# Will this change to a Trainium2 kernel pass its check?

The kernel runs 3 model parts in a row (nemotron, olmoe, olmo) on the 8 cores of one Trainium2 chip. It is written with Tile and Bass and kept as a source tree under src/, which a build step joins into one file. The check builds it, runs it in the instruction-level simulator with the race detector on, and compares the outputs with a reference. The source before the change passes.

## The change

~~~diff
--- a/src/common/norms.py
+++ b/src/common/norms.py
@@ -1,6 +1,8 @@
 from src.common.types import ACT
-def rsqrt(p, out, total, scale, eps):
+def rsqrt(p, out, total, scale, eps, section=None):
     n = out.shape[0]
-    p.nc.scalar.activation(out, total, ACT.Ln, scale=scale, bias=p.arena[eps][:n])
-    p.nc.scalar.activation(out, out, ACT.Exp, scale=-0.5)
+    log = p.nc.scalar.activation(out, total, ACT.Ln, scale=scale, bias=p.arena[eps][:n])
+    if section:
+        section.after("act", log)
+    return p.nc.scalar.activation(out, out, ACT.Exp, scale=-0.5)
 
--- /dev/null
+++ b/src/common/pipeline.py
@@ -0,0 +1,32 @@
+class Engines:
+    def __init__(self, tc):
+        nc = tc.nc
+        self.of = {name: tc.alloc_semaphore("pipe_" + name) for name in ("pe", "dve", "act")}
+        self.queue = {"pe": nc.tensor, "dve": nc.vector, "act": nc.scalar}
+class Pipeline:
+    def __init__(self, p, name):
+        self.tc, self.engines, self.name = p.tc, p.engines, name
+    def __enter__(self):
+        self.done, self.count = {}, dict.fromkeys(self.engines.of, 0)
+        self.guard = self.tc.tile_critical(name=self.name, done=self.done)
+        self.guard.__enter__()
+        return self
+    def __exit__(self, *args):
+        return self.guard.__exit__(*args)
+    def signal(self, engine, ins):
+        ins.then_inc(self.engines.of[engine], 1)
+        self.count[engine] += 1
+        return self.count[engine]
+    def wait(self, engine, on, count):
+        self.engines.queue[engine].wait_ge(self.engines.of[on], count)
+    def after(self, engine, ins):
+        self.wait(engine, engine, self.signal(engine, ins))
+    def uses(self, engine, *tiles, count=None):
+        key = (self.engines.of[engine], count or self.count[engine])
+        self.done.setdefault(key, []).extend(tiles)
+    def chain(self, nc, out, pairs):
+        pairs = list(pairs)
+        for i, (lhsT, rhs) in enumerate(pairs):
+            ins = nc.tensor.matmul(out, lhsT, rhs, start=i == 0, stop=i == len(pairs) - 1)
+        return self.signal("pe", ins)
+
--- a/src/common/program.py
+++ b/src/common/program.py
@@ -10,5 +10,6 @@
     filler: object
     gains: object
     exchange: object
+    engines: object
     cols: object = None
 
--- a/src/olmoe/experts.py
+++ b/src/olmoe/experts.py
@@ -1,36 +1,50 @@
 from src.common import exchange, matmul, norms
+from src.common.pipeline import Pipeline
 from src.common.types import ACT, ALU, F32, P
 from src.olmoe import config as c
-def statistics(p, lane, bank):
-    nc, a, n = p.nc, p.arena, lane.n
-    ps = a.psum(bank, (P, n), F32, "ss2")
-    nc.tensor.matmul(ps[:], a["ones32"][:8, :], a[lane("e_st2all")][:], start=True, stop=True)
-    r = a[lane("e_r2")]
-    norms.rsqrt(p, r[:, 0], ps[:], 1.0 / c.D, c.EPS)
-    nc.vector.tensor_tensor(r[:, 1:], a["e_gateb"][:, :, lane.cols], r[:, 0:1].to_broadcast((P, c.EXPERTS, n)), ALU.mult)
-    a.release(lane("e_st2"), lane("e_st2all"))
-    a.release("e_gateb")
-def up(p, lane, e, banks):
-    nc, a, w = p.nc, p.arena, p.stream
+def up(p, lane, stat_bank, banks):
+    nc, a, w, n = p.nc, p.arena, p.stream, lane.n
+    wide = (P, c.FT, n)
     x = a[lane("e_ugall")][:].rearrange("p r (i t) -> p (r i) t", i=c.TILES)
-    both = []
-    for k, n in enumerate(("gate", "up")):
-        ps = a.psum(banks[k], (P, c.FT, lane.n), F32, n)
-        for f in range(c.FT):
-            matmul.chain(nc, ps[:, f], ((w[f"e_{n}{e}"](j, P * f), x[:, j]) for j in range(c.CH)))
-        both.append(ps)
-    if e == c.EXPERTS - 1:
-        a.release(lane("e_ug"), lane("e_ugall"))
-    return both
-def hidden(p, lane, e, both):
-    nc, a, wide = p.nc, p.arena, (P, c.FT, lane.n)
-    t, r = a[lane(f"e_t{e % 2}")], a[lane("e_r2")]
-    nc.vector.tensor_tensor(t[:, 0], both[0][:], r[:, 0:1].to_broadcast(wide), ALU.mult)
-    nc.scalar.activation(t[:, 0], t[:, 0], ACT.Silu)
-    nc.vector.tensor_tensor(t[:, 1], both[1][:], r[:, 1 + e : 2 + e].to_broadcast(wide), ALU.mult)
-    nc.vector.tensor_tensor(a[lane("e_hid")][:, c.FT * e : c.FT * (e + 1)], t[:, 0], t[:, 1], ALU.mult)
-    if e == c.EXPERTS - 1:
-        a.release(lane("e_t0"), lane("e_t1"), lane("e_r2"))
+    st, r, hid = a[lane("e_st2all")], a[lane("e_r2")], a[lane("e_hid")]
+    temps, gates, ones = [a[lane(f"e_t{k}")] for k in range(2)], a["e_gateb"], a["ones32"]
+    sums = [a.psum(b, wide, F32, "expert") for b in banks]
+    ss = a.psum(stat_bank, (P, n), F32, "ss2")
+    emptied = {}
+    with Pipeline(p, "experts") as s:
+        for e in range(c.EXPERTS):
+            full = []
+            for k, name in enumerate(("gate", "up")):
+                ps, weights = sums[2 * (e % 2) + k], w[f"e_{name}{e}"]
+                if e >= 2:
+                    s.wait("pe", "dve", emptied[e - 2, k])
+                for f in range(c.FT):
+                    count = s.chain(nc, ps[:, f], ((weights(j, P * f), x[:, j]) for j in range(c.CH)))
+                s.uses("pe", *weights.tiles)
+                full.append(count)
+            if e == 0:
+                statistics(p, s, ss, st, r, ones)
+                s.after("dve", nc.vector.tensor_tensor(r[:, 1:], gates[:, :, lane.cols], r[:, 0:1].to_broadcast((P, c.EXPERTS, n)), ALU.mult))
+                nc.scalar.preload_act_table(ACT.Silu)
+            t = temps[e % 2]
+            for k in range(2):
+                s.wait("dve", "pe", full[k])
+                scale = r[:, (1 + e) * k : (1 + e) * k + 1].to_broadcast(wide)
+                emptied[e, k] = s.signal("dve", nc.vector.tensor_tensor(t[:, k], sums[2 * (e % 2) + k][:], scale, ALU.mult))
+            s.wait("act", "dve", emptied[e, 0])
+            s.wait("dve", "act", s.signal("act", nc.scalar.activation(t[:, 0], t[:, 0], ACT.Silu)))
+            s.wait("dve", "dve", emptied[e, 1])
+            s.signal("dve", nc.vector.tensor_tensor(hid[:, c.FT * e : c.FT * (e + 1)], t[:, 0], t[:, 1], ALU.mult))
+        s.uses("pe", a[lane("e_ugall")], st, ones)
+        s.uses("act", ss, p.arena[c.EPS])
+        s.uses("dve", hid, r, gates, *sums, *temps)
+    for e in range(c.EXPERTS):
+        w.done(f"e_gate{e}", f"e_up{e}")
+    a.release(lane("e_ug"), lane("e_ugall"), lane("e_t0"), lane("e_t1"), lane("e_r2"), lane("e_st2"), lane("e_st2all"), "e_gateb")
+def statistics(p, s, ss, st, r, ones):
+    nc = p.nc
+    s.wait("act", "pe", s.signal("pe", nc.tensor.matmul(ss[:], ones[:8, :], st[:], start=True, stop=True)))
+    s.wait("dve", "act", s.signal("act", norms.rsqrt(p, r[:, 0], ss[:], 1.0 / c.D, c.EPS, s)))
 def down(p, lane, banks):
     nc, a, w = p.nc, p.arena, p.stream
     n = 8 * c.TILES // len(banks)
--- a/src/schedule.py
+++ b/src/schedule.py
@@ -4,6 +4,7 @@
 from src.common.exchange import Exchange
 from src.common.filler import Filler
 from src.common.gains import Gains
+from src.common.pipeline import Engines
 from src.common.program import Program
 from src.common.stream import Stream
 from src.common.types import ACT
@@ -79,9 +80,10 @@
     run_all(turn)
     n_prenorm.sums_low(p)
     n_prenorm.normalize_low(p)
+    run_some(multiply, n_prenorm.PER)
     turn = n_prenorm.turn(p, NB, (4, 5, 6))
+    run_all(turn)
     run_all(multiply)
-    run_all(turn)
     n_prenorm.tables(p, 7)
     n_qkv.evacuate(p, NA, qkv_a, 3)
     n_qkv.rotate(p, NA, (3,))
@@ -151,13 +153,7 @@
     p.filler.run(4)
     warm.run(p, 10, 5)
     p.exchange.open("e_recvA", "x2A", "x2B", "o_stall", "o_mixall", "o_yall", "o_recv", "o_ffall")
-    for e in range(4):
-        both = experts.up(p, E, e, ((0, 1), (2, 3))[e % 2])
-        p.stream.done(f"e_gate{e}", f"e_up{e}")
-        if e == 0:
-            experts.statistics(p, E, 4)
-            p.nc.scalar.preload_act_table(ACT.Silu)
-        experts.hidden(p, E, e, both)
+    experts.up(p, E, 4, (0, 1, 2, 3))
     p.nc.scalar.preload_act_table_set(LN_EXP)
     experts.down(p, E, (4, 5, 6, 7))
     p.stream.done(*(f"e_down{e}" for e in range(4)))
@@ -181,7 +177,7 @@
     nc = tc.nc
     gains = Gains(n_config.GAINS + e_config.GAINS + o_config.GAINS)
     arena = Arena(tc, stack, consts.BUFS + gains.plan() + n_plan.BUFS + e_plan.BUFS + o_plan.BUFS)
-    p = Program(tc, nc, ins, outs, arena, Stream(tc, arena), Filler(), gains, Exchange(tc, arena))
+    p = Program(tc, nc, ins, outs, arena, Stream(tc, arena), Filler(), gains, Exchange(tc, arena), Engines(tc))
     pid = nc.gpsimd.partition_id()
     p.cols = lambda n: bass.ds(pid * n, n)
     nc.scalar.preload_act_table_set(LN_EXP)
~~~

## Review

The change moves the expert loop into one critical section with hand-written semaphores and reorders multiply and turn. Which definitions and uses of tile_critical, .tiles and run_some exist in src/common?

~~~text
$ grep -rnE 'tile_critical|\.tiles|def |class |run_some' src/common
src/common/warm.py:2:def run(p, n, bank):
src/common/filler.py:2:class Filler:
src/common/filler.py:3:    def __init__(self):
src/common/filler.py:5:    def add(self, units):
src/common/filler.py:7:    def run(self, n):
src/common/filler.py:14:    def finish(self):
src/common/arena.py:5:class Buf:
src/common/arena.py:10:    def nbytes(self):
src/common/arena.py:15:class Bytes:
src/common/arena.py:16:    def __init__(self, size):
src/common/arena.py:18:    def take(self, n, lo, hi, tight=False):
src/common/arena.py:41:    def give(self, lo, hi):
src/common/arena.py:44:class Arena:
src/common/arena.py:45:    def __init__(self, tc, stack, bufs):
src/common/arena.py:51:        self.tiles, self.at, self.gone, self.count = {}, {}, set(), 0
src/common/arena.py:52:    def __getitem__(self, name):
src/common/arena.py:53:        if name not in self.tiles:
src/common/arena.py:59:            self.tiles[name] = self.raw(b.shape, b.dtype, at, name)
src/common/arena.py:60:        return self.tiles[name]
src/common/arena.py:61:    def largest(self):
src/common/arena.py:63:    def release(self, *names):
src/common/arena.py:65:            del self.tiles[name]
src/common/arena.py:69:    def raw(self, shape, dtype, offset, name):
src/common/arena.py:71:    def psum(self, bank, shape, dtype, name="ps"):
src/common/gains.py:3:class Gains:
src/common/gains.py:4:    def __init__(self, vectors):
src/common/gains.py:11:    def plan(self):
src/common/gains.py:13:    def load(self, p):
src/common/gains.py:16:    def build(self, p, bank):
src/common/gains.py:23:    def f32(self, p, name):
src/common/gains.py:26:    def bf16(self, p, name):
src/common/stream.py:7:class Weights:
src/common/stream.py:8:    def __init__(self, name, step, runs, run):
src/common/stream.py:9:        self.name, self.step, self.runs, self.run, self.tiles, self.bytes = name, step, runs, run, [], []
src/common/stream.py:10:    def __call__(self, j, at, n=P):
src/common/stream.py:14:        assert i < len(self.tiles), f"chunk {j} of {self.name} is not loaded"
src/common/stream.py:15:        return self.tiles[i][:, j % self.step, d : d + n]
src/common/stream.py:17:class Piece:
src/common/stream.py:21:class Stream:
src/common/stream.py:22:    def __init__(self, tc, arena):
(70 lines in all)
~~~

The list showed Weights.tiles at src/common/stream.py:9 and no tile_critical in src/common among the 40 printed lines of 70. How does the stream load, grow and free weight tiles, and at what moment does done issue new loads?

~~~text
$ cat -n src/common/stream.py | sed -n '1,80p'
1	from collections import deque
2	from dataclasses import dataclass
3	from src.common.arena import USABLE
4	from src.common.types import BF16, BYTES, P
5	RING = 8
6	PIECE = 2**19
7	class Weights:
8	    def __init__(self, name, step, runs, run):
9	        self.name, self.step, self.runs, self.run, self.tiles, self.bytes = name, step, runs, run, [], []
10	    def __call__(self, j, at, n=P):
11	        r, d = divmod(at, self.run)
12	        assert d + n <= self.run
13	        i = j // self.step * self.runs + r
14	        assert i < len(self.tiles), f"chunk {j} of {self.name} is not loaded"
15	        return self.tiles[i][:, j % self.step, d : d + n]
16	@dataclass
17	class Piece:
18	    weights: Weights
19	    src: object
20	    shape: tuple
21	class Stream:
22	    def __init__(self, tc, arena):
23	        self.tc, self.nc, self.arena = tc, tc.nc, arena
24	        self.waiting, self.live = deque(), {}
25	        self.ring = deque(tc.alloc_semaphore(f"stream{i}") for i in range(RING))
26	    def load(self, name, src, shape, run=None):
27	        run = run or shape[2]
28	        step = shape[1] if src is None else min(shape[1], max(1, PIECE // (run * BYTES[BF16] * P)))
29	        w = self.live[name] = Weights(name, step, shape[2] // run, run)
30	        for a in range(0, shape[1], step):
31	            b = min(a + step, shape[1])
32	            for r in range(0, shape[2], run):
33	                self.waiting.append(Piece(w, None if src is None else src[:, a:b, r : r + run], (P, b - a, run)))
34	    def pump(self):
35	        while self.waiting:
36	            w, shape = self.waiting[0].weights, self.waiting[0].shape
37	            n = shape[1] * shape[2] * BYTES[BF16]
38	            lo = self.arena.bytes.take(n, self.arena.floor, USABLE)
39	            if lo is None:
40	                return
41	            w.bytes.append((lo, lo + n))
42	            w.tiles.append(self.arena.raw(shape, BF16, lo, f"{w.name}_{len(w.tiles)}"))
43	            src = self.waiting.popleft().src
44	            if src is not None:
45	                sem = self.ring[0]
46	                self.ring.rotate(-1)
47	                with self.tc.tile_critical(name="load", done={(sem, 16): [w.tiles[-1]]}):
48	                    self.nc.sync.dma_start(out=w.tiles[-1][:], in_=src).then_inc(sem, 16)
49	    def done(self, *names):
50	        for name in names:
51	            for lo, hi in self.live.pop(name).bytes:
52	                self.arena.bytes.give(lo, hi)
53	        self.pump()
54	    def __getitem__(self, name):
55	        return self.live[name]
~~~

The earlier list showed the arena's release and psum at src/common/arena.py:63 and 71. How are tiles placed and released, and what does a PSUM tile use as its slot?

~~~text
$ cat -n src/common/arena.py | sed -n '1,80p'
1	from dataclasses import dataclass
2	from src.common.types import BANK, BYTES
3	USABLE = 207 * 1024
4	@dataclass(frozen=True)
5	class Buf:
6	    name: str
7	    shape: tuple
8	    dtype: object
9	    @property
10	    def nbytes(self):
11	        n = BYTES[self.dtype]
12	        for d in self.shape[1:]:
13	            n *= d
14	        return -(-n // 32) * 32
15	class Bytes:
16	    def __init__(self, size):
17	        self.free, self.clock = [(0, size, 0)], 0
18	    def take(self, n, lo, hi, tight=False):
19	        holes = []
20	        for a, b, t in self.free:
21	            a, b = max(a, lo), min(b, hi)
22	            if a < b and holes and holes[-1][-1][1] == a:
23	                holes[-1].append((a, b, t))
24	            elif a < b:
25	                holes.append([(a, b, t)])
26	        best = None
27	        for hole in holes:
28	            size = hole[-1][1] - hole[0][0]
29	            for i, (start, _, _) in enumerate(hole):
30	                if hole[-1][1] < start + n:
31	                    break
32	                since = max(t for a, _, t in hole[i:] if a < start + n)
33	                rank = (size, since) if tight else (since,)
34	                if best is None or rank < best[0]:
35	                    best = (rank, start)
36	        if best is None:
37	            return None
38	        a0, b0 = best[1], best[1] + n
39	        self.free = sorted(x for a, b, t in self.free for x in ((a, min(b, a0), t), (max(a, b0), b, t)) if x[0] < x[1])
40	        return a0
41	    def give(self, lo, hi):
42	        self.clock += 1
43	        self.free = sorted([*self.free, (lo, hi, self.clock)])
44	class Arena:
45	    def __init__(self, tc, stack, bufs):
46	        self.bufs = {b.name: b for b in bufs}
47	        assert len(self.bufs) == len(bufs), "two buffers of one name"
48	        self.pool = stack.enter_context(tc.sbuf_pool(name="arena", bufs=1))
49	        self.banks = stack.enter_context(tc.psum_pool(name="banks", bufs=1))
50	        self.bytes, self.floor, self.peak = Bytes(USABLE), 0, 0
51	        self.tiles, self.at, self.gone, self.count = {}, {}, set(), 0
52	    def __getitem__(self, name):
53	        if name not in self.tiles:
54	            assert name not in self.gone, f"{name} was given back"
55	            b = self.bufs[name]
56	            at = self.bytes.take(b.nbytes, 0, self.floor, tight=True)
57	            assert at is not None, f"no room for {name} ({b.nbytes} bytes) below {self.floor}; {self.largest()}"
58	            self.at[name], self.peak = at, max(self.peak, at + b.nbytes)
59	            self.tiles[name] = self.raw(b.shape, b.dtype, at, name)
60	        return self.tiles[name]
61	    def largest(self):
62	        return sorted(((self.bufs[n].nbytes, n) for n in self.at), reverse=True)[:14]
63	    def release(self, *names):
64	        for name in names:
65	            del self.tiles[name]
66	            at = self.at.pop(name)
67	            self.bytes.give(at, at + self.bufs[name].nbytes)
68	            self.gone.add(name)
69	    def raw(self, shape, dtype, offset, name):
70	        return self.pool.tile(list(shape), dtype, name=name, offset=offset)
71	    def psum(self, bank, shape, dtype, name="ps"):
72	        assert 0 <= bank < 8
73	        self.count += 1
74	        return self.banks.tile(list(shape), dtype, name=f"{name}_{self.count}", offset=bank * BANK)
~~~

Weights.__call__ asserts that a chunk is loaded (stream.py:14), and pump runs in done (53); arena.py:53-60 allocates on first use and 74 makes PSUM tiles by bank. Open hazards: unloaded expert chunks, tiles of the section without a semaphore entry, PSUM bank reuse, semaphore counts across sections, the multiply and turn order. What does the schedule load and free before the expert loop?

~~~text
$ cat -n src/schedule.py | sed -n '1,80p'
1	import concourse.bass as bass
2	from src.common import consts, warm
3	from src.common.arena import Arena
4	from src.common.exchange import Exchange
5	from src.common.filler import Filler
6	from src.common.gains import Gains
7	from src.common.program import Program
8	from src.common.stream import Stream
9	from src.common.types import ACT
10	from src.nemotron import attention as n_attention
11	from src.nemotron import ffn as n_ffn
12	from src.nemotron import handover as n_handover
13	from src.nemotron import out_proj as n_out
14	from src.nemotron import plan as n_plan
15	from src.nemotron import prenorm as n_prenorm
16	from src.nemotron import qkv as n_qkv
17	from src.nemotron import config as n_config
18	from src.nemotron.config import A as NA, B as NB
19	from src.olmo import attention as o_attention
20	from src.olmo import cache
21	from src.olmo import config as o_config
22	from src.olmo import constants
23	from src.olmo import ffn as o_ffn
24	from src.olmo import finish
25	from src.olmo import out_proj as o_out
26	from src.olmo import plan as o_plan
27	from src.olmo import qkv as o_qkv
28	from src.olmoe import attention as e_attention
29	from src.olmoe import config as e_config
30	from src.olmoe.config import ALL_TOKENS as E
31	from src.olmoe import experts
32	from src.olmoe import handover as e_handover
33	from src.olmoe import out_proj as e_out
34	from src.olmoe import plan as e_plan
35	from src.olmoe import prenorm as e_prenorm
36	from src.olmoe import qkv as e_qkv
37	FLOOR = {"nemotron": 60 * 1024, "olmoe": 60 * 1024, "olmo": 32 * 1024}
38	def loads(p):
39	    n_plan.attention_loads(p)
40	    n_plan.ffn_loads(p)
41	    e_plan.attention_loads(p)
42	    for e in range(4):
43	        e_plan.up_loads(p, e)
44	    for e in range(4):
45	        e_plan.down_loads(p, e)
46	    o_plan.turned_keys(p)
47	    for g in range(cache.GROUPS):
48	        o_plan.cache_load(p, "k", g)
49	    o_plan.qkv_loads(p)
50	    for g in range(cache.GROUPS):
51	        o_plan.cache_load(p, "v", g)
52	    o_plan.rest_loads(p)
53	def run_some(units, n):
54	    for _ in range(n):
55	        next(units, None)
56	def run_all(units):
57	    for _ in units:
58	        pass
59	LN_EXP = "natural_log_exp_and_others"
60	def nemotron(p):
61	    n_prenorm.load(p)
62	    p.stream.pump()
63	    p.exchange.open("n_mixallA", "n_mixallB", "n_ugallA", "n_stallA", "n_ugallB", "n_stallB")
64	    consts.build(p.nc, p.arena)
65	    n_prenorm.load_late(p)
66	    p.gains.load(p)
67	    e_prenorm.load(p)
68	    constants.load(p)
69	    warm.run(p, 26, 7)
70	    n_prenorm.normalize_top(p)
71	    n_prenorm.gains(p, 3)
72	    turn = n_prenorm.turn(p, NA, (4, 5, 6))
73	    outs_a, qkv_a = n_qkv.tiles(p, NA, (0, 1))
74	    multiply = n_qkv.multiply(p, NA, outs_a)
75	    run_some(turn, 2)
76	    for _ in range(2):
77	        run_some(multiply, n_prenorm.PER)
78	        run_some(turn, 1)
79	    run_all(turn)
80	    n_prenorm.sums_low(p)
~~~

The lines from 81 of src/schedule.py are not yet seen. Which banks, loads, openings and releases stand around turn, multiply and the expert loop, and how many experts are queued in the stream?

~~~text
$ cat -n src/schedule.py | sed -n '81,160p'
81	    n_prenorm.normalize_low(p)
82	    turn = n_prenorm.turn(p, NB, (4, 5, 6))
83	    run_all(multiply)
84	    run_all(turn)
85	    n_prenorm.tables(p, 7)
86	    n_qkv.evacuate(p, NA, qkv_a, 3)
87	    n_qkv.rotate(p, NA, (3,))
88	    outs_b, qkv_b = n_qkv.tiles(p, NB, (2,))
89	    multiply = n_qkv.multiply(p, NB, outs_b)
90	    run_some(multiply, 12)
91	    n_attention.scores(p, 0, (4,))
92	    n_attention.weights(p, 0)
93	    run_all(multiply)
94	    n_qkv.release(p)
95	    n_attention.mix(p, NA, 0, (5, 6))
96	    n_attention.send(p, NA)
97	    n_qkv.evacuate(p, NB, qkv_b, 3)
98	    n_qkv.rotate(p, NB, (3,))
99	    n_attention.scores(p, 1, (4, 5))
100	    n_prenorm.own_slice(p, (0, 7))
101	    n_attention.weights(p, 1)
102	    warm.run(p, 6, 7)
103	    n_attention.mix(p, NB, 1, (4, 5, 6))
104	    n_attention.send(p, NB)
105	    p.gains.build(p, 7)
106	    n_prenorm.gains_behind(p)
107	    n_out.run(p, NA, (0, 1, 2))
108	    e_prenorm.constants(p, (7, 3))
109	    constants.run(p, 7)
110	    warm.run(p, 6, 7)
111	    n_out.run(p, NB, (4, 5, 6))
112	    p.stream.done("n_wo")
113	    for lane in (NA, NB):
114	        n_handover.unshift(p, lane)
115	    p.exchange.open("n_recvA", "x1A", "n_recvB", "x1B", "e_stallA", "e_mixallA", "e_ugallA", "e_st2allA")
116	    tiles = n_ffn.up_fast(p, NA, (0, 1, 2), 3)
117	    n_ffn.hidden_fast(p, NA, tiles)
118	    up = n_ffn.up_slow(p, NB, (0, 1))
119	    n_ffn.statistics(p, NB, 3)
120	    run_all(up)
121	    n_ffn.release(p, "up")
122	    n_ffn.down_fast(p, NA, (3, 4, 5, 6, 7, 2))
123	    down = n_ffn.down_slow(p, NB, (4, 5))
124	    run_some(down, 4)
125	    n_handover.run(p, NA, 3)
126	    run_all(down)
127	    n_ffn.release(p, "down")
128	    n_ffn.send(p, NB)
129	    warm.run(p, 20, 7)
130	def olmoe(p):
131	    e_prenorm.own_slice(p, E)
132	    e_prenorm.run(p, E)
133	    qk, v = e_qkv.multiply(p, E, (0, 1))
134	    p.stream.done("e_wq", "e_wk", "e_wv")
135	    e_prenorm.statistics(p, E, 2)
136	    e_qkv.send_sums(p, E, qk, 3)
137	    e_qkv.rotate(p, E, v, 4)
138	    n_handover.run(p, NB, 5)
139	    p.filler.add(n_handover.output(p, NA, (6, 7)))
140	    p.filler.run(1)
141	    e_attention.norm(p, E, 2)
142	    e_attention.scores(p, E, (0,))
143	    e_attention.weights(p, E)
144	    p.filler.run(1)
145	    e_attention.mix(p, E, (1, 3))
146	    p.filler.run(2)
147	    p.filler.add(n_handover.output(p, NB, (6, 7)))
148	    warm.run(p, 10, 5)
149	    e_out.run(p, E, (0, 2))
150	    p.stream.done("e_wo")
151	    p.filler.run(4)
152	    warm.run(p, 10, 5)
153	    p.exchange.open("e_recvA", "x2A", "x2B", "o_stall", "o_mixall", "o_yall", "o_recv", "o_ffall")
154	    for e in range(4):
155	        both = experts.up(p, E, e, ((0, 1), (2, 3))[e % 2])
156	        p.stream.done(f"e_gate{e}", f"e_up{e}")
157	        if e == 0:
158	            experts.statistics(p, E, 4)
159	            p.nc.scalar.preload_act_table(ACT.Silu)
160	        experts.hidden(p, E, e, both)
~~~

The schedule frees e_wo at src/schedule.py:150 before the section, and queues four expert pairs then four downs (42-45). It finishes multiply before the NB turn at 82-84; the change puts the rest of multiply after that turn. How do the library's critical sections use done?

~~~text
$ grep -rnE 'def tile_critical|critical.*done|done.*critical|def (alloc_semaphore|preload_act_table)|def wait_ge|sem_clear|def then_inc|self.done|done:' lib/concourse
(library or docs, not printed)
~~~

The turn and multiply generators are consumed at src/schedule.py:72-84 but defined in the prenorm and qkv modules. Which tiles and PSUM banks does each turn step use, and what is PER?

~~~text
$ cat -n src/nemotron/prenorm.py | sed -n '1,80p'
1	from src.common import norms, rope
2	from src.common.types import ACT, ALU, BF16, F32, P
3	from src.nemotron import config as c
4	LOW = c.T - c.TOP
5	HALVES = ((0, 0, c.TOP), (1, c.TOP, LOW))
6	PER = 6
7	def load(p):
8	    nc, a, ins = p.nc, p.arena, p.ins
9	    x = ins["nemotron_x"]
10	    for k in range(3):
11	        nc.sync.dma_start(out=a["n_x0"][:, 1024 * k : 1024 * (k + 1)], in_=x[: c.TOP, 1024 * k : 1024 * (k + 1)])
12	    nc.sync.dma_start(out=a["n_x1"][:], in_=x[c.TOP :, :])
13	    for k, name in enumerate(("nemotron_g_a", "nemotron_b_a")):
14	        nc.scalar.dma_start(out=a["n_gbrow"][12 * k : 12 * (k + 1), :], in_=ins[name][:].rearrange("(a n) -> a n", n=256))
15	def load_late(p):
16	    nc, a, ins = p.nc, p.arena, p.ins
17	    rope.load(p, ins["nemotron_cos"], ins["nemotron_sin"], c.T, c.ROPE_HALF, a["n_rope"][:])
18	    for k, at, n in HALVES:
19	        nc.gpsimd.dma_start(out=a[f"n_own{k}"][:], in_=ins["nemotron_x"][at : at + n, p.cols(c.COLS)])
20	def gains(p, bank):
21	    nc, a = p.nc, p.arena
22	    ps = a.psum(bank, (P, 2, 24), BF16, "gb")
23	    for b in range(2):
24	        nc.tensor.transpose(ps[:, b], a["n_gbrow"][:, b::2], a["ident"][:24, :24])
25	    nc.vector.tensor_copy(a["n_gb"][:].rearrange("p k (a b) -> p k a b", b=2), ps[:].rearrange("p b (k a) -> p k a b", k=2))
26	def gains_behind(p):
27	    ug = p.arena["n_ugA"][:].rearrange("p (i t) -> p i t", i=c.TILES)
28	    for k, name in enumerate(("nemotron_g_m", "nemotron_b_m")):
29	        p.nc.vector.tensor_copy(ug[:, :, c.A.n + k], p.gains.bf16(p, name))
30	def normalize_top(p):
31	    nc, x, stat = p.nc, p.arena["n_x0"], p.arena["n_stat0"]
32	    six = stat[:, 0:36].rearrange("p (n s) -> p n s", s=6)
33	    for i in range(6):
34	        nc.vector.bn_stats(six[:, i], x[:, 512 * i : 512 * (i + 1)])
35	    nc.vector.bn_aggr(stat[:, 60:62], six)
36	    norms.rsqrt(p, stat[:, 61:62], stat[:, 61:62], 1.0, c.EPS)
37	    nc.vector.tensor_scalar(x[:], x[:], stat[:, 60:61], stat[:, 61:62], ALU.subtract, ALU.mult)
38	def sums_low(p):
39	    nc, x, stat, scratch = p.nc, p.arena["n_x1"], p.arena["n_stat1"], p.arena["n_scr"]
40	    nc.scalar.activation(scratch[:], x[:], ACT.Copy, accum_out=stat[:, 0:1])
41	    nc.vector.tensor_scalar(stat[:, 60:61], stat[:, 0:1], 1.0 / c.D, None, ALU.mult)
42	    nc.vector.tensor_scalar(stat[:, 1:2], stat[:, 0:1], -1.0 / c.D, None, ALU.mult)
43	    nc.scalar.activation(scratch[:], x[:], ACT.Square, bias=stat[:, 1:2], accum_out=stat[:, 2:3])
44	    norms.rsqrt(p, stat[:, 61:62], stat[:, 2:3], 1.0 / c.D, c.EPS)
45	def normalize_low(p):
46	    x, stat = p.arena["n_x1"], p.arena["n_stat1"]
47	    p.nc.vector.tensor_scalar(x[:], x[:], stat[:, 60:61], stat[:, 61:62], ALU.subtract, ALU.mult)
48	def turn(p, lane, banks):
49	    nc, a, n = p.nc, p.arena, lane.n
50	    h, x = a[lane("n_h")], a["n_x0" if lane is c.A else "n_x1"]
51	    for turn, k in enumerate(range(0, c.CH, PER)):
52	        ps = a.psum(banks[turn % len(banks)], (P, PER, n), BF16, "hT")
53	        for j in range(PER):
54	            first = 256 * ((k + j) // 2) + (k + j) % 2
55	            nc.tensor.transpose(ps[:, j], x[:, first : first + 255 : 2], a["ident"][:n, :n])
56	        for j in range(PER):
57	            i = k + j
58	            gain, bias = (a["n_gb"][:, k, i : i + 1] for k in range(2))
59	            if i % 2 == 0:
60	                nc.vector.tensor_scalar(h[:, i], ps[:, j], gain, bias, ALU.mult, ALU.add)
61	            else:
62	                nc.scalar.activation(h[:, i], ps[:, j], ACT.Identity, scale=gain, bias=bias)
63	        yield
64	    a.release(*(("n_x0",) if lane is c.A else ("n_x1", "n_scr", "n_gbrow", "n_gb")))
65	def own_slice(p, banks):
66	    nc, a, mean = p.nc, p.arena, p.arena["n_meanb"]
67	    mb = a.psum(banks[0], (P, c.T), F32, "meanb")
68	    ps = a.psum(banks[1], (P, c.TILES, c.T), BF16, "ownT")
69	    for k, at, n in HALVES:
70	        stat, own = a[f"n_stat{k}"], a[f"n_own{k}"]
71	        nc.tensor.matmul(mb[:, at : at + n], stat[:, 60:61].to_broadcast((n, P)), a["ident32"][:n, :n], start=True, stop=True)
72	        for i in range(c.TILES):
73	            nc.tensor.transpose(ps[:, i, at : at + n], own[:, P * i : P * (i + 1)], a["ident"][:n, :n])
74	    nc.vector.tensor_copy(mean[:], mb[:])
75	    nc.vector.tensor_tensor(a["n_xc"][:], ps[:], mean[:].unsqueeze(1).to_broadcast((P, c.TILES, c.T)), ALU.subtract)
76	    a.release("n_own0", "n_own1", "n_stat0", "n_stat1")
77	def tables(p, bank):
78	    a = p.arena
79	    rope.build(p, c.T, c.ROPE_HALF, a["n_rope"][:], a["n_cos"][:], a["n_sin"][:], bank)
80	    a.release("n_rope")
~~~

The turn steps use PSUM banks 4 to 6, tile n_h of the lane and PER = 6 (prenorm.py:6, 48-64). The library grep pointed to tile_critical at tile_rust.pyi:849 and alloc_semaphore at 734. What does a section with done wait for at entry?

~~~text
$ cat -n lib/concourse/tile_rust.pyi | sed -n '846,924p'
(library or docs, not printed)
~~~

Allocations follow the arena floor, and Weights.tiles must hold each chunk (stream.py:14). Which sizes and buffers does the OLMoE plan name?

~~~text
$ grep -rnE . src/olmoe/plan.py
1:from src.common.arena import Buf
2:from src.common.types import BF16, F32, P
3:from src.olmoe import config as c
4:BUFS = [
5:    Buf("e_rope", (P, 2, 1, 2, c.HALF), BF16),
6:    Buf("e_cos", (P, c.T), BF16),
7:    Buf("e_sin", (P, c.T), BF16),
8:    Buf("e_gates", (P, c.EXPERTS), BF16),
9:    Buf("e_gateb", (P, c.EXPERTS, c.T), F32),
10:    Buf("e_qk", (P, 4, c.T), BF16),
11:]
12:n = c.T
13:BUFS += [
14:    Buf("e_xgA", (P, c.CH, n), BF16),
15:    Buf("e_sqA", (P, c.CH, n), BF16),
16:    Buf("e_rstdbA", (P, n), F32),
17:    Buf("e_rstdtA", (n, 1), F32),
18:    Buf("e_raw4A", (P, 4, n), F32),
19:    Buf("e_sq4A", (P, 4, n), BF16),
20:    Buf("e_stA", (1, 2 * n), F32),
21:    Buf("e_stallA", (8, 2 * n), F32),
22:    Buf("e_rqkA", (P, 2, n), F32),
23:    Buf("e_qgA", (P, 4, n), BF16),
24:    Buf("e_qrA", (P, 4, n), F32),
25:    Buf("e_qtA", (P, 4, n), F32),
26:    Buf("e_vA", (n, c.COLS), BF16),
27:    Buf("e_sA", (n, c.HEADS, n), F32),
28:    Buf("e_pA", (n, c.HEADS, n), BF16),
29:    Buf("e_smA", (n, 32), F32),
30:    Buf("e_mixA", (P, c.HEADS * n), BF16),
31:    Buf("e_mixallA", (P, 8, c.HEADS * n), BF16),
32:    Buf("e_xA", (P, c.TILES, n), F32),
33:    Buf("e_sq2A", (P, c.TILES, n), BF16),
34:    Buf("e_ugA", (P, c.TILES * n), BF16),
35:    Buf("e_ugallA", (P, 8, c.TILES * n), BF16),
36:    Buf("e_st2A", (1, n), F32),
37:    Buf("e_st2allA", (8, n), F32),
38:    Buf("e_r2A", (P, 1 + c.EXPERTS, n), F32),
39:    Buf("e_t0A", (P, 2, c.FT, n), F32),
40:    Buf("e_t1A", (P, 2, c.FT, n), F32),
(62 lines in all)
~~~

The stub at tile_rust.pyi:849 gives only the signature, not what done does; the plan lists the buffers e_t0A, e_t1A, e_r2A, e_gateb and e_st2allA, whose sizes need constants. What do the docs say of done and of its reading time?

~~~text
$ grep -rnE 'done=|tile_critical|done ' docs
(library or docs, not printed)
~~~

The docs grep pointed to 02-tile.md:118-160: between two instructions of a section's body Tile puts no wait, even on the same engine, and done values count from the section's entry. What exactly must done cover, and when is the dictionary read?

~~~text
$ cat -n docs/trainium-docs/programming-models/02-tile.md | sed -n '116,172p'
(library or docs, not printed)
~~~

Lines 147-169 of 02-tile.md answer: done is read at section close, counts start at entry and must be exact, order inside belongs to the kernel. Still open: whether eight up matrices fit above the 60 KiB floor, and whether multiply releases the lane's n_h before turn allocates the next. Which sizes, loads, yields and n_h uses decide both?

~~~text
$ grep -rnE 'yield|"n_h"|release\(lane\("n_|load\(f"e_|load\(.*\{e\}|^([A-Z_]+, )*(FT|CH|EXPERTS|T|D)(, [A-Z_]+)* = |Buf\(.*"e_hid|floor =' src
src/nemotron/handover.py:12:    a.release(lane("n_part"), lane("n_recv"), lane("n_u"))
src/nemotron/handover.py:32:                    yield
src/nemotron/handover.py:34:            yield
src/nemotron/config.py:2:T = 192
src/nemotron/config.py:4:D = 3072
src/nemotron/config.py:5:CH = D // 128
src/nemotron/config.py:11:FT = FF // 128
src/nemotron/plan.py:36:        Buf(lane("n_h"), (P, c.CH, n), BF16),
src/nemotron/ffn.py:15:    a.release(lane("n_st"), lane("n_stall"))
src/nemotron/ffn.py:27:    p.arena.release(lane("n_ugall"), lane("n_ug"))
src/nemotron/ffn.py:41:        yield
src/nemotron/ffn.py:44:    p.arena.release(lane("n_ugall"), lane("n_ug"), "n_gw")
src/nemotron/ffn.py:56:    p.arena.release(lane("n_t0"), lane("n_t1"), lane("n_mr"))
src/nemotron/ffn.py:69:    a.release(lane("n_hid"))
src/nemotron/ffn.py:79:        yield
src/nemotron/ffn.py:81:    a.release(lane("n_hid"))
src/nemotron/out_proj.py:23:    a.release(lane("n_mix"), lane("n_mixall"), lane("n_sq"))
src/nemotron/qkv.py:15:    h = p.arena[lane("n_h")]
src/nemotron/qkv.py:18:        yield
src/nemotron/qkv.py:19:    p.arena.release(lane("n_h"))
src/nemotron/qkv.py:29:    a.release(lane("n_vT"))
src/nemotron/prenorm.py:50:    h, x = a[lane("n_h")], a["n_x0" if lane is c.A else "n_x1"]
src/nemotron/prenorm.py:63:        yield
src/olmoe/handover.py:25:            yield
src/olmoe/config.py:2:T = 128
src/olmoe/config.py:3:D = 2048
src/olmoe/config.py:4:CH = D // 128
src/olmoe/config.py:8:EXPERTS = 4
src/olmoe/config.py:10:FT = FF // 128
src/olmoe/plan.py:41:    Buf("e_hidA", (P, c.EXPERTS * c.FT, n), BF16),
src/olmoe/plan.py:55:        p.stream.load(f"e_w{n}", w, (P, c.CH, c.COLS))
src/olmoe/plan.py:59:        p.stream.load(f"e_{n}{e}", w, (P, c.CH, c.FF))
src/olmoe/plan.py:62:    p.stream.load(f"e_down{e}", w, (P, c.FT, c.D), run=1024)
src/olmo/config.py:2:D = 2048
src/olmo/config.py:3:CH = D // 128
src/olmo/config.py:11:FT = FF // 128
src/olmo/cache.py:18:                yield
src/olmo/cache.py:20:        yield
~~~

The lines show qkv.py:19 releasing n_h after its last yield, so the new order keeps two n_h tiles live. The total live bytes below the floor were not counted and stay open. Does the changed kernel build, run and match the reference?

## Verdict

1. The change puts four experts into one section with pe, dve and act semaphores, and moves the NB turn before the part of the NA multiply that is left after three runs of PER steps. 02-tile.md:118-169 now leaves the body's order to the kernel.
2. Inside the body: Ln to Exp waits on act, Exp to DVE on act, the r multiply on dve. Each bank pair is refilled after emptied[e-2, k]. DVE waits for full[k], Silu for emptied[e, 0], the product for Silu and emptied[e, 1]. No circular wait appears: expert 2's PE wait needs expert 0, whose matmuls stand ahead of it.
3. At the edges: done is read at close (02-tile.md:147). Weights are listed at their own pe count, and the listed final counts equal the increments. The last t and r readers are on dve, ss on act.
4. Loaded chunks (stream.py:14): the PSUM tile of FT x 128 x 4 bytes in a 2 KiB bank, a size not read here, likely gives FT of at most 4. Eight matrices are then at most 8 x 16 x 512 x 2 = 131072 bytes, below (207 - 60) x 1024 = 150528. Earlier weights are likely all freed.
5. Risk that weighs most, still open: memory below 60 KiB. The section keeps e_gateb 2048, e_st2A 512 and e_st2allA 512 bytes beside the temporaries, and prenorm.py:50 takes n_h of NB before qkv.py:19 frees that of NA. Live totals were not read; both additions are small and likely fit.

Forecast: passes.

## The check

~~~text
tile_stack_nemotron_olmoe_olmo.py: 43 modules, 1637 lines
Relative error of output 0 in the simulator: 5.199e-03
Relative error of output 1 in the simulator: 5.935e-03
Relative error of output 2 in the simulator: 7.795e-03
1 passed
~~~

## What the pass rests on

The check passed with relative errors 5.199e-03, 5.935e-03 and 7.795e-03, so the kernel builds, runs and matches. The body's PSUM reuse rests on one PE wait for DVE, since by 02-tile.md:118 Tile puts none between two instructions of a section's body. What does the check report when experts 2 and 3 refill the banks without it?

In experts.up, sums holds four PSUM tiles that experts 0 and 2, and 1 and 3, share. The wait of pe on dve for emptied[e - 2, k] keeps the matmuls of expert e from overwriting a tile that DVE still has to scale into t. Tile adds no waits between the instructions of the section's body, and the other waits that its body writes stand on DVE or ACT. Without this one, PE can start expert 2 while DVE has yet to read expert 0's sums, so the race detector should report a matmul write against the DVE read.

~~~diff
--- a/src/olmoe/experts.py
+++ b/src/olmoe/experts.py
@@ -16,8 +16,6 @@
             full = []
             for k, name in enumerate(("gate", "up")):
                 ps, weights = sums[2 * (e % 2) + k], w[f"e_{name}{e}"]
-                if e >= 2:
-                    s.wait("pe", "dve", emptied[e - 2, k])
                 for f in range(c.FT):
                     count = s.chain(nc, ps[:, f], ((weights(j, P * f), x[:, j]) for j in range(c.CH)))
                 s.uses("pe", *weights.tiles)
~~~

The build should succeed, then the simulator run should stop with a RaceCondition between a PE matmul write to an expert PSUM tile and the DVE tensor_tensor that reads the same tile two experts earlier.

~~~text
tile_stack_nemotron_olmoe_olmo.py: 43 modules, 1635 lines
E   concourse.bass_interp.WorkerRaceCondition: Worker process crashed during simulation: 1 (exit code 1), 2 (exit code 1), 3 (exit code 1), 4 (exit code 1), 5 (exit code 1), 6 (exit code 1), 7 (exit code 1), 8 (exit code 1)
E   Worker 1 raised bass_rust.PsumBankConflict: PSUM bank conflict (core 0): PE WRITE(expert_89_2903) and the earlier DVE READ(expert_89_2903) both use PSUM bank 0, partitions 0-31, and nothing orders them: the earlier instruction is DVE instruction #185 and engine PE is only synchronized with DVE instructions through #183. Two engines may not access one 2048-byte PSUM bank within the same 32-partition quadrant at the same time, reads included and whether or not their bytes overlap (here partitions 0-127 on DVE and 0-127 on PE): the bank is one single-ported RAM per partition and the hardware does not arbitrate. On trn2 the NEFF runs to completion and NRT reports TRAINIUM_NC_ERROR_TYPE_PSUM_COLLISION (NRT_EXEC_COMPLETED_WITH_ERR, code 1004), a colliding read can return corrupted data and a colliding Activation or DVE write is mostly dropped; measured for every pairing of a PE write, an Activation read or write and a DVE read or write in one block, clean across quadrants and across banks. Order the two with a semaphore wait, or put them on different banks. (neuron-cc's scheduler fence
E   Prior Instruction I-3048 : DVE TensorTensor wait:S[DMAHOSTGEN1_88]>=64 out=[dt.float32@e_t0A_2901_set:[[1024, 128], [1, 512]]] in=[dt.float32@expert_89_2903_set:[[512, 128], [1, 512]], dt.float32@e_r2A_2899_set:[[640, 128], [0, 4], [1, 128]]] op=AluOpType.mult  update:S[pipe_dve]++1 layer=timed_kernel
E   Current Instruction I-3193 :  PE Matmult wait:S[stream1]>=192 out=[dt.float32@expert_89_2903_set:[[512, 128], [1, 128]]] in=[dt.bfloat16@e_ugallA_1345_set:[[2048, 128], [1, 128]], dt.bfloat16@e_gate2_0_2415_set:[[2048, 128], [1, 128]]] start_tensor_calc=True stop_tensor_calc=False tile_size=(128, 128) tile_position=(0, 0)  layer=timed_kernel
E   Prior READ AP: PhysicalAccessPattern(ap=[[512, 128], [1, 512]], offset=0, dtype=dt.float32, dynamic_ap_info=None, memref='expert_89_2903', memsetref='expert_89_2903_set', shape_register=None, bass_ap=None)
E   Current WRITE AP: PhysicalAccessPattern(ap=[[512, 128], [1, 128]], offset=0, dtype=dt.float32, dynamic_ap_info=None, memref='expert_89_2903', memsetref='expert_89_2903_set', shape_register=None, bass_ap=None)
E   Prior Instruction Traceback:
E     File "test_sim_stack_nemotron_olmoe_olmo.py", line 1161, in test_tile_stack_nemotron_olmoe_olmo
E       _rtest()
E     File "test_sim_stack_nemotron_olmoe_olmo.py", line 867, in test_tile_stack_nemotron_olmoe_olmo
E       _ret = tile_stack_nemotron_olmoe_olmo_kernel(tc, ins, outs)
E     File "src/main.py:10, in tile_stack_nemotron_olmoe_olmo_kernel
E       schedule__run(tc, stack, ins, outs)
E     File "src/schedule.py:188, in schedule__run
E       layer(p)
E     File "src/schedule.py:156, in schedule__olmoe
E       olmoe_experts__up(p, olmoe_config__ALL_TOKENS, 4, (0, 1, 2, 3))
E     File "src/olmoe/experts.py:31, in olmoe_experts__up
E       emptied[e, k] = s.signal("dve", nc.vector.tensor_tensor(t[:, k], sums[2 * (e % 2) + k][:], scale, common_types__ALU.mult))
E   Current Instruction Traceback:
E     File "test_sim_stack_nemotron_olmoe_olmo.py", line 1161, in test_tile_stack_nemotron_olmoe_olmo
E       _rtest()
E     File "test_sim_stack_nemotron_olmoe_olmo.py", line 867, in test_tile_stack_nemotron_olmoe_olmo
E       _ret = tile_stack_nemotron_olmoe_olmo_kernel(tc, ins, outs)
E     File "src/main.py:10, in tile_stack_nemotron_olmoe_olmo_kernel
E       schedule__run(tc, stack, ins, outs)
E     File "src/schedule.py:188, in schedule__run
E       layer(p)
E     File "src/schedule.py:156, in schedule__olmoe
E       olmoe_experts__up(p, olmoe_config__ALL_TOKENS, 4, (0, 1, 2, 3))
E     File "src/olmoe/experts.py:20, in olmoe_experts__up
E       count = s.chain(nc, ps[:, f], ((weights(j, common_types__P * f), x[:, j]) for j in range(olmoe_config__CH)))
E     File "src/common/pipeline.py:30, in chain
E       ins = nc.tensor.matmul(out, lhsT, rhs, start=i == 0, stop=i == len(pairs) - 1)
E   (The other workers' errors are in this exception's `raised`, and on stderr.)
1 failed
~~~

## Why

In src/olmoe/experts.py, experts 0 and 2 share PSUM tiles in `sums`, as do experts 1 and 3. Before refilling them, PE waits on `pipe_dve` for `emptied[e - 2, k]`. The changed kernel passed. With only that wait removed, the run failed with `PsumBankConflict`: PE's matmul with `e_gate2` weights wrote `expert_89` in bank 0, and nothing ordered it behind DVE's earlier read of that tile, whose result goes to `e_t0A`. The runs do not isolate the section's other waits, its `done` entries, the moved `multiply` and `turn`, or the room below the arena floor.

To carry away: reusing an expert's PSUM bank two experts later held where PE's write was ordered behind DVE's read of the earlier sums, and failed where nothing ordered the two.

Read before the verdict: src/common/stream.py:1-80, src/common/arena.py:1-80, src/schedule.py:1-80, src/schedule.py:81-160, src/nemotron/prenorm.py:1-80, lib/concourse/tile_rust.pyi:846-924, docs/trainium-docs/programming-models/02-tile.md:116-172.
